# Will this change to a Trainium2 kernel pass its check?

The kernel runs 3 model parts in a row (t5enc, olmod, granited) on the 8 cores of one Trainium2 chip. It is written with Tile and Bass and kept as a source tree under src/, which a build step joins into one file. The check builds it, runs it in the instruction-level simulator with the race detector on, and compares the outputs with a reference. The source before the change passes.

## The change

~~~diff
--- a/src/common/stream.py
+++ b/src/common/stream.py
@@ -42,6 +42,8 @@
             self.log.append(self.nc.sync.dma_start(out=load.part, in_=load.src, **kw).ins.name)
     def payload_sent(self):
         self.nc.gpsimd.nop().then_inc(self.payloads, 1)
+    def payload_soon(self):
+        self.nc.vector.nop().then_inc(self.payloads, 1)
     def vectors(self, name, moves, scattered=None):
         nc, sem = self.nc, self.tc.alloc_semaphore(name)
         tiles = list({id(t): t for t, _, _ in moves}.values())
--- a/src/granited/attn.py
+++ b/src/granited/attn.py
@@ -58,11 +58,11 @@
     a, b = (
         x.rearrange("p (n h t d) -> p d t h n", h=2, t=2, d=2) for x in (mx[0:64, 0:128], L.part[:])
     )
+    L.stream.payload_soon()
     for d in range(2):
         half = mt[64 * d : 64 * d + 64].rearrange("p t (h n) -> p t h n", h=2)
         nc.vector.tensor_tensor(half, a[:, d], b[:, d], op=ALU.add)
     L.ex.gather(("mix", l), L.got["mix", l][:], mt[:].rearrange("p t b -> p (t b)"))
-    L.stream.payload_sent()
 def attend(L, l):
     softmax(L, scores(L))
     transpose_weights(L)
--- a/src/granited/config.py
+++ b/src/granited/config.py
@@ -10,8 +10,8 @@
 KTW = 264
 LANES = {0: 8}
 PIECE = 1024
-O_BEHIND = (4, 0, 0)
-HOLDS = {12: 3, 16: 4, 37: 5, 42: 6, 50: 7, 57: 8, 73: 9, 79: 10, 87: 11, 93: 12, 109: 13, 116: 14}
+O_BEHIND = (6, 0, 0)
+HOLDS = {12: 3, 16: 4, 33: 5, 36: 6, 46: 7, 50: 8, 68: 9, 72: 10, 81: 11, 84: 12, 102: 13, 108: 14}
 SPEC = {
     "g_m": (None, EVERY),
     "w_q": (None, None, EVERY),
--- a/src/granited/mlp.py
+++ b/src/granited/mlp.py
@@ -21,11 +21,11 @@
     side_by_side(nc, outs, columns, range(5, 16), start=False)
     nc.scalar.activation(L.th[:], gu[:, 0:128], ACTF.Tanh, scale=rh)
     nc.vector.scalar_tensor_tensor(L.ga[:], L.th[:], 1.0, gu[:, 0:128], op0=ALU.add, op1=ALU.mult)
+    L.stream.payload_soon()
     nc.vector.scalar_tensor_tensor(L.hid[:], L.ga[:], rr, gu[:, 128:256], op0=ALU.mult, op1=ALU.mult)
     ht = L.ht_ring.tile([128, 128], BF16, "ht")
     nc.vector.transpose(ht[:], L.hid[:].rearrange("p (f t) -> p t f", t=4))
     L.ex.gather(("hid", l), L.got["hid", l][:], ht[:])
-    L.stream.payload_sent()
 def down(L, l):
     y, hid = L.ps.bank("yd"), L.got["hid", l]
     for t in range(2):
--- a/src/granited/residual.py
+++ b/src/granited/residual.py
@@ -29,11 +29,11 @@
     nc = L.nc
     pay = L.pay_ring.tile([128, 64], BF16, "pay")
     half = gain(L.half_gains, L.sent)
+    L.stream.payload_soon()
     for t in range(2):
         s = slice(B * t, B * t + B)
         plus(nc, pay[:, s], y[:, s], half[:, t : t + 1], L.gx[:, s])
     L.ex.gather((kind, l), L.got[kind, l][:], pay[:])
-    L.stream.payload_sent()
     x = L.x_ring.tile([128, 64], F32, "resid")
     plus(nc, x[:], y, 0.5, L.x[:])
     L.x = x
~~~

## Review

The diff adds payload_soon in src/common/stream.py, which increments the semaphore payloads from nc.vector where payload_sent increments it from nc.gpsimd. This read of the whole file asks who waits on payloads, what the counts in HOLDS mean, and which queue carries the held loads.

~~~text
$ cat -n src/common/stream.py | sed -n '1,80p'
1	from contextlib import nullcontext
2	from typing import Any, NamedTuple
3	class Load(NamedTuple):
4	    tile: Any
5	    src: Any
6	    part: Any = None
7	    piece: int | None = None
8	    hold: int = 0
9	    lanes: int = 0
10	class Stream:
11	    LANES = 10
12	    def __init__(self, tc):
13	        self.tc, self.nc = tc, tc.nc
14	        self.ring = [tc.alloc_semaphore(f"lane{n}") for n in range(self.LANES)]
15	        self.lanes, self.lane = self.LANES, -1
16	        self.payloads = tc.alloc_semaphore("payloads")
17	        self.log = []
18	    def run(self, name, loads):
19	        count, done, moves = [0] * self.LANES, {}, []
20	        for load in loads:
21	            self.lanes = load.lanes or self.lanes
22	            lane = self.lane = (self.lane + 1) % self.lanes
23	            moves.append((load, self.ring[lane], count[lane]))
24	            count[lane] += 16
25	            done.setdefault((self.ring[lane], count[lane]), []).append(load.tile)
26	        with self.tc.tile_critical(name=name, done=done) as section:
27	            for load, sem, before in moves:
28	                self._start(load, sem, before)
29	        self.log.append(section.name)
30	    def _start(self, load, sem, before):
31	        sp = self.nc.sync
32	        if load.hold:
33	            sp.wait_ge(self.payloads, load.hold)
34	        if before:
35	            sp.wait_ge(sem, before)
36	        out = load.tile[:] if load.part is None else load.part
37	        kw = {} if load.piece is None else {"max_dma_last_dim": load.piece}
38	        sp.dma_start(out=out, in_=load.src, **kw).then_inc(sem, 16)
39	    def plain(self, *loads):
40	        for load in loads:
41	            kw = {} if load.piece is None else {"max_dma_last_dim": load.piece}
42	            self.log.append(self.nc.sync.dma_start(out=load.part, in_=load.src, **kw).ins.name)
43	    def payload_sent(self):
44	        self.nc.gpsimd.nop().then_inc(self.payloads, 1)
45	    def vectors(self, name, moves, scattered=None):
46	        nc, sem = self.nc, self.tc.alloc_semaphore(name)
47	        tiles = list({id(t): t for t, _, _ in moves}.values())
48	        short = nc.allow_non_contiguous_dma(reason=scattered) if scattered else nullcontext()
49	        with short, self.tc.tile_critical(name=name, done={(sem, 16 * len(moves)): tiles}) as section:
50	            for _, part, src in moves:
51	                nc.scalar.dma_start(out=part, in_=src).then_inc(sem, 16)
52	        self.log.append(section.name)
53	    def own(self, out, src):
54	        self.log.append(self.nc.gpsimd.dma_start(out=out, in_=src).ins.name)
~~~

The read showed _start waits on sp for payloads to reach load.hold (lines 32 to 33) and run wraps the loads in one tile_critical section (lines 26 to 28). From payload_sent and HOLDS in the diff, this grep asks which callers increment payloads in the whole of src/ and where HOLDS and O_BEHIND are used.

~~~text
$ grep -rnE 'payload|HOLDS|O_BEHIND|hold=|tile_critical|Stream\(|\.stream\b' src
src/olmod/down.py:37:    L.stream.payload_sent()
src/olmod/down.py:55:    L.stream.payload_sent()
src/olmod/config.py:27:GATE_UP_HOLDS, DOWN_HOLDS = {6: 1}, (2, 2, 2, 2, 2, 2)
src/olmod/attn.py:57:    L.stream.payload_sent()
src/olmod/loads.py:4:from src.common.stream import Load
src/olmod/loads.py:5:from src.olmod.config import D, DC, DOWN_HOLDS, EARLY, FL, GATE_UP_HOLDS, GU, HD, HL, LANES, NG, NJ, NL, PIECE, SHORT
src/olmod/loads.py:13:    L.stream.vectors("olmod_rows", moves)
src/olmod/loads.py:17:    L.stream.run("olmod_qkv", [Load(t, src, piece=SHORT, lanes=EARLY) for t, src in zip(L.wqkv, srcs)])
src/olmod/loads.py:21:        L.stream.plain(*[Load(None, flat[:, n, :], t, piece=SHORT) for n, t in enumerate(tiles)])
src/olmod/loads.py:29:    L.stream.run(f"olmod_{name}{len(tiles)}", loads)
src/olmod/loads.py:36:    L.stream.run("olmod_wo", [Load(L.wo, by_partition(L.ins["w_o"]), piece=PIECE)])
src/olmod/loads.py:45:            hold = 0 if k else GATE_UP_HOLDS.get(n, 0)
src/olmod/loads.py:46:            loads.append(Load(t, src[2 * (n // 2) + k], t[:, k], piece=PIECE, hold=hold, lanes=LANES))
src/olmod/loads.py:47:    L.stream.run(f"olmod_gate_up{upto}", loads)
src/olmod/loads.py:52:    holds = iter(DOWN_HOLDS)
src/olmod/loads.py:57:        loads.append(Load(t, src, piece=piece, hold=next(holds)))
src/olmod/loads.py:67:    L.stream.run("olmod_down", loads)
src/olmod/residual.py:22:    L.stream.payload_sent()
src/schedule.py:78:        see_all(kit.tc, kit.nc.sync, kit.stream.log, ex.log)
src/common/handover.py:5:    kit.stream.own(own, x[:, bass.ds(kit.rank * width, width)])
src/common/section.py:7:        return self.tc.tile_critical(name=self.name, done=done)
src/common/kit.py:3:from src.common.stream import Stream
src/common/kit.py:7:        self.stream = Stream(tc)
src/common/kit.py:14:        self.arena, self.stream, self.ex, self.const = kit.arena, kit.stream, kit.ex, kit.const
src/common/stream.py:16:        self.payloads = tc.alloc_semaphore("payloads")
src/common/stream.py:26:        with self.tc.tile_critical(name=name, done=done) as section:
src/common/stream.py:33:            sp.wait_ge(self.payloads, load.hold)
src/common/stream.py:43:    def payload_sent(self):
src/common/stream.py:44:        self.nc.gpsimd.nop().then_inc(self.payloads, 1)
src/common/stream.py:49:        with short, self.tc.tile_critical(name=name, done={(sem, 16 * len(moves)): tiles}) as section:
src/common/exchange.py:33:    def arrive(self, key, aps, hold=False):
src/granited/config.py:13:O_BEHIND = (4, 0, 0)
src/granited/config.py:14:HOLDS = {12: 3, 16: 4, 37: 5, 42: 6, 50: 7, 57: 8, 73: 9, 79: 10, 87: 11, 93: 12, 109: 13, 116: 14}
src/granited/mlp.py:28:    L.stream.payload_sent()
src/granited/attn.py:65:    L.stream.payload_sent()
src/granited/loads.py:5:from src.common.stream import Load
src/granited/loads.py:6:from src.granited.config import HOLDS, LANES, LAYERS, O_BEHIND, OWN, PIECE
src/granited/loads.py:29:        if n == O_BEHIND[l]:
src/granited/loads.py:47:            loads.append(Load(t, src, t[:, where], piece=piece, hold=HOLDS.get(n, 0), lanes=LANES.get(n, 0)))
src/granited/loads.py:48:    L.stream.run(f"granited_{l}_{upto}", loads)
(50 lines in all)
~~~

The grep showed one shared Stream (kit.py line 7), payload_sent calls in olmod attn, residual and down as well as two in granited, and holds in olmod and granited loads. Granited residual came from the diff but fell outside the 40 lines. This read, from those results, asks how granited numbers its loads, where O_BEHIND and hold apply.

~~~text
$ cat -n src/granited/loads.py | sed -n '1,75p'
1	from concourse import bass
2	from src.common.base import BF16
3	from src.common.layout import by_tile, span
4	from src.common.rope import angle_moves
5	from src.common.stream import Load
6	from src.granited.config import HOLDS, LANES, LAYERS, O_BEHIND, OWN, PIECE
7	def rows_of(L, l):
8	    rows = {
9	        n: L.ins[n][l].rearrange("(r q t) n -> q r (t n)", r=8, t=4 if n == "w_down" else 2)
10	        for n in ("w_k", "w_v", "w_q", "w_gate", "w_up", "w_down")
11	    }
12	    if l == 0:
13	        for n in ("w_k", "w_v", "w_q"):
14	            rows[n] = L.ins[n][0].rearrange("(q r t) n -> q r (t n)", q=128, r=8)
15	    return rows
16	def quarters(rows, src):
17	    n = rows // 4
18	    return [(span(i, 1, n), src[:, span(i, 1, n)]) for i in range(rows // n)]
19	def tiles(L, l):
20	    ins, rows = L.ins, rows_of(L, l)
21	    k = ins["k_past"][l].rearrange("(i b) o (h s) e -> (b h) i (o s e)", i=2, h=8)
22	    v = ins["v_past"][l].rearrange("(w c) o (h s) e -> (c h) w (o s e)", c=2, h=64)
23	    for n in range(2):
24	        yield f"k{n}", L.k_ring, (1, 2048), [(slice(0, 1), k[:, n : n + 1])]
25	    yield "kv", L.kv_ring, (2, 8, 128), [(0, rows["w_k"]), (1, rows["w_v"])]
26	    yield "q", L.q_ring, (8, 512), quarters(8, rows["w_q"])
27	    yield "v", L.v_ring, (16, 256), quarters(16, v)
28	    for n in range(8):
29	        if n == O_BEHIND[l]:
30	            yield "o", L.o_ring, (16, 256), quarters(16, by_tile(ins["w_o"][l]))
31	        sides = enumerate(("w_gate", "w_up"))
32	        yield f"gu{n}", L.gu_ring, (2, 1, 1024), [(m, rows[w][:, n : n + 1]) for m, w in sides]
33	    for n in range(4):
34	        parts = [(slice(i, i + 1), rows["w_down"][:, 2 * n + i : 2 * n + i + 1]) for i in range(2)]
35	        yield f"d{n}", L.d_ring, (2, 1024), parts
36	def begin(L):
37	    L.w, L.loads = {}, -1
38	    L.in_order = ((l, *tile) for l in range(LAYERS) for tile in tiles(L, l))
39	def until(L, l, upto):
40	    loads = []
41	    while (l, upto) not in L.w:
42	        layer, key, ring, shape, moves = next(L.in_order)
43	        t = L.w[layer, key] = ring.tile([128, *shape], BF16, "w_" + key)
44	        for where, src in moves:
45	            n = L.loads = L.loads + 1
46	            piece = None if key in ("kv", "q", "v", "o") else PIECE
47	            loads.append(Load(t, src, t[:, where], piece=piece, hold=HOLDS.get(n, 0), lanes=LANES.get(n, 0)))
48	    L.stream.run(f"granited_{l}_{upto}", loads)
49	def vectors(L):
50	    split = "l (q t) -> q l t"
51	    gain0 = L.ins["g_a"][0].rearrange("(q j) -> q j", q=128)
52	    moves = angle_moves(L.angles, L.ins, 32, 4)
53	    moves += [(L.gain0, L.gain0[:], gain0), (L.gains, L.gains[:, 1], L.ins["g_m"].rearrange(split, t=2))]
54	    L.stream.vectors("granited_vectors", moves)
55	def own_gains(L):
56	    own = L.ins["g_a"][:, bass.ds(L.kit.rank * OWN, OWN)]
57	    L.stream.own(L.gains[:, 0], own.rearrange("l (q t) -> q l t", t=2))
~~~

The grep showed payload_sent at lines 37 and 55 of src/olmod/down.py, increments from gpsimd on the same semaphore that the changed granited increments from vector. This read asks what orders the last olmod increments.

~~~text
$ cat -n src/olmod/down.py | sed -n '1,70p'
1	from src.common.base import F32, N_CORES
2	from src.common.evacuate import copier
3	from src.common.exchange import SLICES
4	from src.common.layout import span
5	from src.common.matmul import side_by_side
6	from src.common.section import Counters
7	from src.olmod.config import B, FH
8	from src.olmod.rows import column_halves, gain_half, square_half
9	def down_block(L, half, f, q):
10	    for n in range(2):
11	        last = L.nc.tensor.matmul(
12	            L.ps_z[n][q][64 * n : 64 * n + B, :], L.hidt[half][:, f, :], L.wd[half][f][n][q],
13	            start=half == f == 0, stop=half == 1 and f == FH - 1,
14	        )
15	    return last
16	def down(L, blocks):
17	    if blocks[0] == 0:
18	        L.ps_z = [[L.ps.tile([128, 512], F32, "ps_z") for q in range(2)] for n in range(2)]
19	    for f in blocks:
20	        for q in range(2):
21	            down_block(L, 0, f, q)
22	def finish_down(L):
23	    nc, c = L.nc, Counters(L.tc, "down", "summed", "packed")
24	    sums = [*L.ps_z[0], *L.ps_z[1]]
25	    with c.section(summed={2: [L.hidt[1], *L.wd_tiles[1]]}, packed={4: [L.z_mine, *sums]}):
26	        for f in range(FH):
27	            for q in range(2):
28	                last = down_block(L, 1, f, q)
29	                if f == FH - 1:
30	                    c.step(last, "summed")
31	        for n, engine in enumerate((nc.vector, nc.scalar)):
32	            for q in range(2):
33	                c.wait(engine, "summed", q + 1)
34	                here = L.z_mine[:, span(2 * n + q, 1, 512)]
35	                c.step(copier(nc, n)(here, L.ps_z[n][q][64 * n : 64 * n + B, :]), "packed")
36	    L.ex.scatter("z", L.z_all[:], L.z_mine[:], SLICES)
37	    L.stream.payload_sent()
38	def sum_partials(L):
39	    nc, c = L.nc, Counters(L.tc, "sum", "added", "squared", "scaled", "packed")
40	    tiles, ps = column_halves(L, "ps_sum")
41	    eye = L.const.ident
42	    packed = [L.d_mine, L.gains, *L.junk, *tiles]
43	    with c.section(added={1: [L.z_all, eye]}, squared={1: []}, scaled={1: []}, packed={2: packed}):
44	        part = lambda r, n: (eye[:B, :B], L.z_all[:, r, span(n, 1)])
45	        c.step(side_by_side(nc, ps, part, range(N_CORES)), "added")
46	        c.wait(nc.scalar, "added", 1)
47	        c.wait(nc.vector, "added", 1)
48	        for n in range(2):
49	            if n:
50	                c.wait(nc.scalar, "scaled", 1)
51	                c.wait(nc.vector, "squared", 1)
52	            c.step(square_half(L, L.d_mine, ps, n), "packed" if n else "squared")
53	            c.step(gain_half(L, L.d_mine, ps, 1, 1 - n), "packed" if n else "scaled")
54	    L.ex.gather("d", L.d_all[:], L.d_mine[:])
55	    L.stream.payload_sent()
~~~

The grep showed see_all at line 78 of src/schedule.py, which takes the stream log. This read asks in which order the olmod and granited parts run, so that the value of payloads at each held load can be counted.

~~~text
$ cat -n src/schedule.py | sed -n '1,80p'
1	from src.common.handover import keep_rows
2	from src.common.order import see_all
3	from src.common.script import Runner
4	from src.granited import steps as granited
5	from src.granited.config import B as GRANITED_ROWS
6	from src.olmod import steps as olmod
7	from src.olmod.config import B as OLMOD_ROWS
8	from src.olmod.config import HD as NEW_WIDTH
9	from src.olmod.config import NG as NEW_GROUPS
10	from src.t5enc import plan
11	from src.t5enc import steps as t5enc
12	START = """
13	    B6 T0 U0 B1 T1 U1 B1 K0 T2 R0 K1 E0 R1 U2 E1 T3 K2 R2 E2 U3 T4 K3 R3 U4 E3 T5 K4 R4 K5 E4 U5
14	    R5 E5 Q0 V0
15	"""
16	ATTENTION = """
17	    S0 Q2 S1 Q1 P0 V5 S2 V1 P1 V4 S3 V3 P2 S4 V2 P3 S5 A0 Q3 A1 N0 P4 M0 A2 P5 S6 Q4 S7 A3 N1
18	    Q5 P6 M1 S8 A4 Y0 P7 A5 S9 N2 O0 P8 A6 X0 S10 H1 A7 M2 N3 P9 S11 O1
19	"""
20	LAST_ATTENTION = """
21	    A8 M3 A9 N4 P10 Y3 P11 X1 M4 A10 A11 F00 N5 O2 O3 M5
22	"""
23	FIRST_HIDDEN = """
24	    F01 X2 F02 F03 X3 O4 O5 X4 F04 X5
25	"""
26	FEED_FORWARD = """
27	    olmod.allocate olmod.load_qkv G1 D0 olmod.rows J0 G2 Z0 D1 olmod.load_keys:8 J1 G3 Z1 D2 I0
28	    olmod.x W0 olmod.load_keys:9 J2 G4 Z2 D3 I1 W1 olmod.load_keys:10 olmod.turn_x J3 olmod.rotation
29	    G5 Z3 olmod.load_keys:12 olmod.load_values:7 olmod.queries olmod.masks olmod.squares olmod.gain
30	    olmod.tables D4 I2 W2 olmod.new_values D5 I3 olmod.no_keys W3 olmod.no_values
31	    olmod.place_values olmod.load_values:12 olmod.load_output olmod.load_gate_up:2
32	"""
33	KEYS = """
34	    olmod.rotate olmod.keys:0,1,2 olmod.open_scores olmod.keys:3 olmod.norm_qk olmod.keys:4
35	    olmod.place_qk olmod.keys:5 olmod.scores:0 Z4 olmod.keys:6,7 olmod.load_gate_up:3 olmod.scores:1
36	    olmod.keys:8,9 olmod.load_gate_up:4 Z5
37	"""
38	OLMOD = """
39	    keys:10,11 load_gate_up:5 scores:2 load_gate_up:8 t5enc.W4 t5enc.W5 values load_down
40	    granited.allocate mix granited.vectors granited.load_early granited.constants output
41	    granited.own_gains granited.rope residual hidden down settle sum granited.keys:0,0,1,2
42	    result
43	"""
44	GRANITED = """
45	    x load:0 tables first_x project:0 attend:0 out:0
46	    load:1 mlp:0 tables keys:1,0 down:0 next:1 keys:1,1,2,3 project:1 attend:1 out:1
47	    load:2 mlp:1 tables keys:2,0 down:1 next:2 keys:2,1,2,3 project:2 attend:2 out:2
48	    mlp:2 down:2
49	"""
50	def program(kit, t5, ol, gr):
51	    ex, arena = kit.ex, kit.arena
52	    run = Runner({
53	        "t5enc": t5enc.steps(t5),
54	        "olmod": olmod.steps(ol) | {"x": lambda: keep_rows(kit.nc, plan.out_rows(t5, OLMOD_ROWS), ol.xn[:])},
55	        "granited": granited.steps(gr) | {"x": lambda: granited.take_x(gr, ol.res[0:GRANITED_ROWS, :])},
56	    })
57	    t5enc.open_layer(t5)
58	    ol.ss_all = plan.next_landing(t5, 2 * OLMOD_ROWS)
59	    ol.v_new = plan.done_rows(t5, [NEW_GROUPS, NEW_WIDTH])
60	    ol.spare = plan.spare(t5)
61	    run("t5enc", START)
62	    t5enc.late_constants(t5)
63	    with ex.block(plan.block(t5)):
64	        plan.attention_banks(t5)
65	        run("t5enc", ATTENTION)
66	        t5.ring = arena.banks("t5enc last attention")
67	        run("t5enc", LAST_ATTENTION)
68	        t5.ring = arena.banks("t5enc first hidden")
69	        run("t5enc", FIRST_HIDDEN)
70	        t5.ring, t5.down_ring, t5.sums_ring = (arena.banks(f"t5enc {n}") for n in ("ffn", "down", "sums"))
71	        run("t5enc", FEED_FORWARD)
72	        t5.sums_ring = ol.tp
73	        run("t5enc", KEYS)
74	    with ex.block(ol.block):
75	        run("olmod", OLMOD)
76	    with ex.block(gr.block):
77	        run("granited", GRANITED)
78	        see_all(kit.tc, kit.nc.sync, kit.stream.log, ex.log)
79	        run("granited", "finish")
~~~

The reads showed that olmod has four calls of payload_sent while granited's HOLDS begin at 3, with down.py lines 37 and 55 the last olmod increments, and schedule.py runs OLMOD before GRANITED on one Stream. From the semaphore race hazard, this grep asks how the detector decides that different increments can meet one wait.

~~~text
$ grep -rnE 'semaphore.*race|race.*semaphore|SemaphoreRace|different (increment|engine)|unordered (inc|sem)' docs
(library or docs, not printed)
~~~

The read of stream.py showed the wait on sp and the diff changes HOLDS, the counts that numbered loads wait for, and O_BEHIND, which sets the position of tile o among a layer's loads. This read asks which loads the granited load steps put into each section, as steps.py is named in schedule.py line 4.

~~~text
$ cat -n src/granited/steps.py | sed -n '1,80p'
1	from src.common.base import BF16
2	from src.common.constants import LN_EXP, TANH, preload
3	from src.common.evacuate import transposed
4	from src.common.handover import own_columns, store_rows
5	from src.granited import attn, consts, loads, mlp, plan, qkv, residual
6	from src.granited.config import B, OWN
7	def take_x(L, rows):
8	    L.rows = rows
9	    own_columns(L.kit, L.x_own[:], rows, OWN)
10	def project(L, l):
11	    if l == 0:
12	        qkv.project(
13	            L, l, L.xa0, lambda: residual.first_sum_squares(L), lambda: qkv.prep_keys(L, l, (3,))
14	        )
15	    else:
16	        qkv.project(L, l, L.got["xa", l], lambda: residual.sum_squares(L, "xa", l))
17	def attend(L, l):
18	    attn.attend(L, l)
19	    preload(L.nc, TANH)
20	    if l == 0:
21	        consts.halve_gains(L)
22	        residual.load(L)
23	def finish(L):
24	    residual.last(L, L.y)
25	    for t in range(2):
26	        ps = L.ps.tile([B, 128], BF16, "fin")
27	        columns = L.lastx[:, B * t : B * t + B]
28	        transposed(L.nc, L.osb[:, :, t], [columns], L.const.ident[:], ([ps[:]], ps[:]), 1 - t)
29	    got = L.got["last", 0]
30	    L.ex.gather(("last", 0), got[:], L.osb[:].rearrange("b q t -> b (q t)"))
31	    store_rows([L.nc.scalar], L.out, got[:].rearrange("b r n -> b (r n)"))
32	def steps(L):
33	    loads.begin(L)
34	    def down(l):
35	        L.y = mlp.down(L, l)
36	    def keys(l, *groups):
37	        if 0 in groups:
38	            qkv.new_keys(L)
39	        qkv.prep_keys(L, l, groups)
40	    return {
41	        "allocate": lambda: plan.allocate(L),
42	        "constants": lambda: consts.build(L),
43	        "vectors": lambda: loads.vectors(L),
44	        "own_gains": lambda: loads.own_gains(L),
45	        "rope": lambda: consts.rope(L),
46	        "first_x": lambda: residual.first_x(L),
47	        "load_early": lambda: loads.until(L, 0, "q"),
48	        "load": lambda l: loads.until(L, l, "d3"),
49	        "tables": lambda: preload(L.nc, LN_EXP),
50	        "keys": keys,
51	        "project": lambda l: project(L, l),
52	        "attend": lambda l: attend(L, l),
53	        "out": lambda l: residual.send(L, "xm", l, mlp.out_proj(L, l)),
54	        "mlp": lambda l: mlp.gate_up(L, l),
55	        "down": down,
56	        "next": lambda l: residual.send(L, "xa", l, L.y),
57	        "finish": lambda: finish(L),
58	    }
~~~

The diff puts payload_soon before the tensor_tensor adds that read L.part in src/granited/attn.py. This read asks what stands ahead of that nop on the vector queue and whether any of it waits for gpsimd work that follows the last olmod increment.

~~~text
$ cat -n src/granited/attn.py | sed -n '1,75p'
1	from src.common.base import ALU, BF16
2	from src.common.evacuate import halves, scaled
3	from src.common.matmul import side_by_side
4	from src.common.softmax import exps, inverse, minus_max
5	from src.granited.config import B, G, KV
6	def scores(L):
7	    sc = L.ps.bank("sc")
8	    side_by_side(
9	        L.nc,
10	        [sc[32 * j : 32 * j + 32, 0 : KV + 1] for j in range(4)],
11	        lambda i, j: (L.qpad[:, j, 32 * i : 32 * i + 32], L.kt[:, 4 * j + i, 0 : KV + 1]),
12	        range(4),
13	    )
14	    return sc[:, 0 : KV + 1]
15	def softmax(L, sc):
16	    nc, p, st = L.nc, L.p, L.st2
17	    minus_max(nc, st[:, 1:2], [sc])
18	    exps(nc, p[:, 0 : KV + 1], sc, st[:, 1:2], sums=st[:, 2:3])
19	    nc.scalar.copy(L.vnew[0:32, :], L.vn[0:32, 0:128])
20	    inverse(nc, st[:, 3:4], st[:, 2:3])
21	    scaled(nc, L.diag[:], L.const.ident[:], st[:, 3:4])
22	    new = p[:, KV : KV + 1].to_broadcast([128, 32])
23	    nc.vector.scalar_tensor_tensor(L.hotp[:], L.hot[:], st[:, 3:4], new, op0=ALU.mult, op1=ALU.mult)
24	def transpose_weights(L):
25	    nc, pt = L.nc, L.ps.bank("pt")
26	    p4 = L.p[:, 0:KV].rearrange("p (h s) -> p h s", s=4)
27	    d4 = L.diag[:].rearrange("p (v h x) -> p v h x", h=2, x=8)
28	    for s in range(4):
29	        for h in range(2):
30	            out = pt[64 * h : 64 * h + 64, 64 * s : 64 * s + 64]
31	            nc.tensor.matmul(out, p4[:, :, s], d4[:, :, h, :], start=True, stop=True)
32	    pn = L.ps.bank("pn")
33	    nc.tensor.matmul(pn[0:32, 0:128], L.hotp[:], L.const.ident[:], start=True, stop=True)
34	    halves(
35	        L.tc,
36	        lambda s, h: (
37	            L.ptb[s].rearrange("p s (v x) -> p s v x", x=16)[:, :, :, 8 * h : 8 * h + 8],
38	            pt[s, 0:256].rearrange("p (s v x) -> p s v x", s=4, x=8),
39	        ),
40	    )
41	    nc.scalar.copy(L.pnew[0:32, :], pn[0:32, 0:128])
42	def weighted_values(L, l):
43	    nc, vsb, mx = L.nc, L.w[l, "v"], L.ps.bank("mx")
44	    out = mx[:, 0:256].rearrange("p (s v c h g) -> p s v c h g", s=2, c=2, h=2, g=G)
45	    rhs = L.ptb[:].rearrange("p s (v c h g) -> p s v c h g", c=2, h=2, g=G)
46	    for w in range(16):
47	        h, v = divmod(w, 8)
48	        for i in range(2):
49	            first, last = w + i == 0, w + i == 16
50	            if last:
51	                nc.tensor.matmul(mx[0:64, 0:128], L.vnew[:, 0:64], L.pnew[:], start=False, stop=False)
52	            nc.tensor.matmul(
53	                out[:, :, v, :, h], vsb[:, w, 128 * i : 128 * i + 128],
54	                rhs[:, 2 * i : 2 * i + 2, v, :, h], start=first, stop=last,
55	            )
56	    mt = L.mt_ring.tile([128, 2, B], BF16, "mt")
57	    nc.scalar.copy(L.part[:], mx[64:128, 128:256])
58	    a, b = (
59	        x.rearrange("p (n h t d) -> p d t h n", h=2, t=2, d=2) for x in (mx[0:64, 0:128], L.part[:])
60	    )
61	    for d in range(2):
62	        half = mt[64 * d : 64 * d + 64].rearrange("p t (h n) -> p t h n", h=2)
63	        nc.vector.tensor_tensor(half, a[:, d], b[:, d], op=ALU.add)
64	    L.ex.gather(("mix", l), L.got["mix", l][:], mt[:].rearrange("p t b -> p (t b)"))
65	    L.stream.payload_sent()
66	def attend(L, l):
67	    softmax(L, scores(L))
68	    transpose_weights(L)
69	    weighted_values(L, l)
~~~

Line 48 of steps.py shows load:0 to load:2 each end at d3, so O_BEHIND moves no tile between sections, and nothing in attn.py lines 56 to 65 ties the nop to a tile. The docs grep pointed to docs/trainium-docs/programming-models/02-tile.md, lines 135 to 329. From it: may Tile move a nop, and what makes increments race?

~~~text
$ grep -rnE 'nop|traced order|program order|priorit|increments? (of|from|by|on)|two engines|reorder' docs/trainium-docs/programming-models/02-tile.md
(library or docs, not printed)
~~~

Line 110 of that page says Tile keeps dependencies, and the default scheduler lets a ready instruction pass a stalled one; that grep gave no rule on increments of one semaphore from two engines, so this stays open. From it: does this kernel set its own schedule in src/, and which gpsimd work stands between the olmod nops and the granited vector nops?

~~~text
$ grep -rnE 'TileContext|schedul|priorit|linear|see_all|gpsimd\.|add_dep|no_sync|barrier|def send|def gather|keep_order|nop' src
src/olmod/consts.py:20:    L.nc.gpsimd.memset(L.kt_new[:], 0.0)
src/olmod/consts.py:22:    L.nc.gpsimd.memset(L.v_new, 0.0)
src/olmod/qkv.py:23:def send_squares(L):
src/olmod/qkv.py:46:    nc.gpsimd.dma_start(out=L.v_dram[:, :], in_=L.vn[:])
src/olmod/qkv.py:48:    nc.gpsimd.dma_start(out=L.v_new[0:128:SG, :, :], in_=src)
src/main.py:5:from src.schedule import program
src/main.py:14:        tc.manual_schedule(),
src/schedule.py:2:from src.common.order import see_all
src/schedule.py:78:        see_all(kit.tc, kit.nc.sync, kit.stream.log, ex.log)
src/common/stream.py:44:        self.nc.gpsimd.nop().then_inc(self.payloads, 1)
src/common/stream.py:54:        self.log.append(self.nc.gpsimd.dma_start(out=out, in_=src).ins.name)
src/common/order.py:7:def see_all(tc, engine, *groups):
src/common/order.py:8:    nop = engine.nop()
src/common/order.py:11:            after(tc, nop, name, "wait here, not at the exit")
src/common/constants.py:19:    nc.gpsimd.memset(out, 0.0)
src/common/constants.py:20:    nc.gpsimd.affine_select(
src/common/exchange.py:28:    def send(self, key, dst, src, pattern=SLOTS, how="repeat"):
src/common/exchange.py:29:        inc = self.cc.remote_dma_broadcast_einops(dst, src, remote_sem=self._sem(key), **{how: pattern})
src/common/exchange.py:37:    def gather(self, key, dst, src, pattern=SLOTS):
src/common/exchange.py:60:            self.nc.gpsimd.memset(t[0:1, 0:1], 0.0)
src/common/norms.py:8:    nc.gpsimd.tensor_scalar(out, sums, 1.0 / width, eps, ALU.mult, ALU.add)
src/common/norms.py:9:    nc.gpsimd.tensor_tensor(out, out, minus_half, ALU.pow)
src/granited/plan.py:55:def sending(L, z):
src/granited/residual.py:28:def send(L, kind, l, y):
src/t5enc/down.py:20:        mark = L.nc.gpsimd.memset(out_view(L, i)[0:1, 0, 0:1], 0.0)
src/t5enc/stats.py:21:        L.nc.gpsimd.tensor_tensor(total, part[:, 0:n], part[:, n : 2 * n], ALU.add)
src/t5enc/steps.py:17:    nc.gpsimd.memset(L.mhalf[:], -0.5)
src/t5enc/steps.py:18:    L.kit.rank = nc.gpsimd.partition_id()
src/t5enc/steps.py:26:        L.nc.gpsimd.memset(ssq[:], 0.0)
src/t5enc/wo.py:26:def send_xy(L, i):
~~~

The grep showed manual_schedule at src/main.py line 14, so traced order likely holds on each engine, and after olmod's nops gpsimd runs the own DMA (stream.py line 54, called from handover.py line 5). This read of the diff's residual.py asks which engines consume x_own and whether vector waits for them.

~~~text
$ cat -n src/granited/residual.py | sed -n '1,60p'
1	from src.common.base import ALU, BF16, F32
2	from src.common.evacuate import plus, times
3	from src.common.exchange import ONE_ROW
4	from src.common.layout import blocks, every
5	from src.common.matmul import flip_by_matmul
6	from src.common.norms import row_sums, squares, two_summands
7	from src.granited.config import B, LAYERS
8	ORDER = [(which, l) for l in range(LAYERS) for which in (1, 0)]
9	def x_tile(xa, j):
10	    return xa[:, j // 2, B * (j % 2) : B * (j % 2) + B]
11	def pick_rows(L, by_column, scale, out):
12	    junk = L.junk_ring.tile([128, B], F32, "junk")
13	    L.nc.vector.scalar_tensor_tensor(
14	        junk[:], by_column, scale, L.stack32[:], op0=ALU.mult, op1=ALU.mult, accum_out=out
15	    )
16	def gain(table, n):
17	    which, l = ORDER[n]
18	    return table[:, which, l if which else l + 1, :]
19	def next_gx(L):
20	    halves = lambda t: t[:].rearrange("q (t b) -> q t b", t=2)
21	    times(L.nc, halves(L.gx), halves(L.x), gain(L.gains, L.sent).unsqueeze(2).to_broadcast([128, 2, B]))
22	def load(L):
23	    ps = L.ps.bank("x0")
24	    flip_by_matmul(L.nc, blocks(ps, 2, B), every(L.x_own, 2), L.const.ident[0:B, 0:B])
25	    L.x, L.sent = L.x_ring.tile([128, 64], F32, "resid"), 0
26	    L.nc.vector.tensor_copy(L.x[:], ps[:, 0:64])
27	    next_gx(L)
28	def send(L, kind, l, y):
29	    nc = L.nc
30	    pay = L.pay_ring.tile([128, 64], BF16, "pay")
31	    half = gain(L.half_gains, L.sent)
32	    for t in range(2):
33	        s = slice(B * t, B * t + B)
34	        plus(nc, pay[:, s], y[:, s], half[:, t : t + 1], L.gx[:, s])
35	    L.ex.gather((kind, l), L.got[kind, l][:], pay[:])
36	    L.stream.payload_sent()
37	    x = L.x_ring.tile([128, 64], F32, "resid")
38	    plus(nc, x[:], y, 0.5, L.x[:])
39	    L.x = x
40	    L.sent += 1
41	    times(nc, L.sq[:], x[:], x[:])
42	    ps = L.ps.bank("sq")
43	    row_sums(nc, ps[0:1, 0:B], L.const.ones[:, 0:1], blocks(L.sq, 2, B))
44	    row = L.row_ring.tile([1, 2 * B], BF16, "row")
45	    two_summands(nc.vector, row[:, 0:B], row[:, B : 2 * B], ps[0:1, 0:B])
46	    L.ex.gather((kind + "_ss", l), L.got[kind + "_ss", l][:], row[:], ONE_ROW)
47	    if L.sent < len(ORDER) - 1:
48	        next_gx(L)
49	def last(L, y):
50	    plus(L.nc, L.lastx[:], y, 0.5, L.x[:])
51	def sum_squares(L, kind, l):
52	    ss, rows = L.ps.bank("ss"), L.got[kind + "_ss", l]
53	    row_sums(L.nc, ss[:, 0:B], L.const.ones[0:8, :], blocks(rows, 2, B))
54	    return ss[:, 0:B]
55	def first_x(L):
56	    nc, ps = L.nc, L.ps.bank("xt")
57	    flip_by_matmul(nc, blocks(ps, 16, B), every(L.rows, 16), L.const.ident[0:B, 0:B])
58	    times(
59	        nc,
60	        L.xa0[:].rearrange("p r (t b) -> p (r t) b", b=B),
~~~

The read showed x_own is consumed in load (line 24), which steps.py line 22 calls in attend:0 after attn.attend, while first_x reads L.rows; those lines give no order of the first vector nop after olmod's last gpsimd nop. This read of qkv.py, imported in steps.py line 5, asks whether project:0 or the keys step does gpsimd work or an exchange that vector waits for.

~~~text
$ cat -n src/granited/qkv.py | sed -n '1,80p'
1	from src.common.base import ALU, BF16
2	from src.common.evacuate import halves, scaled, transposed
3	from src.common.matmul import accumulate, side_by_side
4	from src.common.norms import by_exp
5	from src.granited.config import B, D, E, KTW, KV
6	from src.granited.residual import pick_rows, x_tile
7	def new_keys(L):
8	    L.kt = L.kt_ring.tile([128, 16, KTW], BF16, "kt")
9	def prep_keys(L, l, groups):
10	    for grp in groups:
11	        dst = L.kt[:, :, 0:KV].rearrange("p b (h s) -> p b h s", s=32)
12	        for half in range(2):
13	            ps = L.pk.tile([128, 4, 16, 8], BF16, "ktp")
14	            first = 8 * grp + 4 * half
15	            at = [(s, i) for s in range(4) for i in range(2)]
16	            outs = [ps[64 * i : 64 * i + 64, s].rearrange("p b h -> p (b h)") for s, i in at]
17	            keys = [L.w[l, f"k{i}"][:, 0, E * (first + s) : E * (first + s) + E] for s, i in at]
18	            bank = outs, ps[:].rearrange("p s b h -> p b h s")
19	            transposed(L.nc, dst[:, :, :, first : first + 4], keys, L.const.ident[:], bank, 1 - half)
20	def project(L, l, xa, sums, before_queries=None):
21	    nc, kt = L.nc, L.kt
22	    kvp, wkv = L.ps.bank("kvp"), L.w[l, "kv"]
23	    def quarter(c, n):
24	        j = 4 * c + n
25	        return x_tile(xa, j), wkv[:, :, j // 2, E * (j % 2) : E * (j % 2) + E]
26	    side_by_side(nc, [kvp[32 * n : 32 * n + 32, 0:128] for n in range(4)], quarter, range(4))
27	    by_exp(nc, L.r[:], sums(), L.eps[:], D, L.lr[:])
28	    pick_rows(L, L.r[:], 1.0, L.st[:, 5:6])
29	    scaled(nc, L.kvs[:], kvp[:, 0:128], L.st[:, 5:6])
30	    if before_queries:
31	        before_queries()
32	    qp, wq = L.ps.bank("qp"), L.w[l, "q"]
33	    for t in range(2):
34	        at = [256 * (j % 2) + 128 * t for j in range(16)]
35	        pairs = [(wq[:, j // 2, at[j] : at[j] + 128], x_tile(xa, j)) for j in range(16)]
36	        accumulate(nc, qp[:, 32 * t : 32 * t + 32], pairs)
37	    nc.vector.scalar_tensor_tensor(
38	        L.qt[:].rearrange("p (t b) -> p t b", t=2),
39	        qp[:, 0:64].rearrange("p (t b) -> p t b", t=2),
40	        E**-0.5,
41	        L.r[:].unsqueeze(1).to_broadcast([128, 2, B]),
42	        op0=ALU.mult,
43	        op1=ALU.mult,
44	    )
45	    kr, L.vn = L.ps.bank("kr"), L.ps.bank("vn")
46	    nc.tensor.matmul(kr[0:64, 0:32], L.kvs[:, 0:64], L.stack[:], start=True, stop=True)
47	    nc.scalar.copy(L.knew[0:64, :], kr[0:64, 0:32])
48	    qr = L.ps.bank("qr")
49	    qr4 = qr[:, 0:128].rearrange("p (b t d) -> p b t d", t=2, d=2)
50	    for d in range(2):
51	        out = qr4[:, :, :, d].rearrange("p b t -> p t b")
52	        nc.tensor.matmul(out, L.rot[:, d, :], L.qt[:], start=True, stop=True)
53	    nc.tensor.matmul(kr[:, 64:96], L.rot[:, 0, :], L.knew[:], start=True, stop=True)
54	    twice = L.kvs[:, 64:128].unsqueeze(1).to_broadcast([128, 2, E])
55	    nc.tensor.matmul(L.vn[0:32, 0:128], L.stack[:], twice, start=True, stop=True)
56	    halves(
57	        L.tc,
58	        lambda s, h: (
59	            L.qpad[s].rearrange("p j (i x) -> p j i x", x=40)[:, :, :, 4 * h : 4 * h + 4],
60	            qr[s, 64 * h : 64 * h + 64].rearrange("p (j i g) -> p j i g", j=4, i=4),
61	        ),
62	    )
63	    halves(L.tc, lambda s, h: (kt[s, :, KV : KV + 1], kr[s, 64 + 16 * h : 80 + 16 * h].unsqueeze(2)))
~~~

The qkv.py lines answer that project and prep_keys issue no gpsimd call and no exchange directly; by_exp itself (line 27) was not read, nor was src/common/exchange.py around ex.block. The open hazard is whether gpsimd's last olmod increment precedes vector's first granited one. What does the check report on the changed kernel?

## Verdict

1. The change moves granited's increments of payloads from gpsimd to vector, ahead of the gathers, moves tile o behind gu5, and shifts HOLDS. 2. Memory: load:0 to load:2 end at d3 (steps.py 48), so o stays in load:0; no section's tile set changes. 3. Deadlock: 40 loads a layer (loads.py 19-35). Hold 5 is at load 33, hold 6 at 36; layer 0's o is at 24 to 27, so attend:0 and out:0 get their weights first. Hold 11 at 81 is met in mlp:1, traced before keys:2,0; manual_schedule (main.py 14) likely keeps that order. 4. Semaphore: olmod still increments from gpsimd (olmod/down.py 37 and 55, olmod/attn.py 57, olmod/residual.py 22). Before, gpsimd's order alone ordered every increment. Now the fifth comes from vector in attend:0, while sp waits for 3 and 4 at loads 12 and 16. 5. The nop at down.py 55 follows the d gather; nothing ties the nop to a tile, so data from that gather does not order it. first_x reads L.rows, x_own is read in attend:0 after attn.attend (steps.py 18 to 22), and qkv.py 20-63 shows no gpsimd call. v is loads 8 to 11, before the first held load. No line read orders vector's increment after gpsimd's fourth, so different increments can meet the wait for 4. 6. Open: by_exp and ex.block in exchange.py were not read and could add an order. The semaphore race weighs most.

Forecast: semaphore race.

## The check

~~~text
tile_stack_t5enc_olmod_granited.py: 50 modules, 2237 lines
E   concourse.bass_interp.WorkerRaceCondition: Worker process crashed during simulation: 1 (exit code 1), 2 (exit code 1), 3 (exit code 1), 4 (exit code 1), 5 (exit code 1), 6 (exit code 1), 7 (exit code 1), 8 (exit code 1)
E   Worker 1 raised bass_rust.SemaphoreRace: DVE (I-6032) increments semaphore 111:payloads from 4 to 5 and is not ordered after SP (I-5751)'s wait for it >= 4, which can be met by Pool (I-5655) (incremented it to 4) and also by this update: on hardware the wait may pass after either.
E   (The other workers' errors are in this exception's `raised`, and on stderr.)
1 failed
~~~

## Finding the cause

The check answered: vector's increment from 4 to 5 is not ordered after SP's wait for 4, which Pool's increment also meets. The grep had listed payload_sent at src/olmod/attn.py line 57 as one Pool increment. This read asks which vector work stands before it and whether a vector nop there could wait for a held load.

~~~text
$ cat -n src/olmod/attn.py | sed -n '20,70p'
20	            L.nc.tensor.matmul(ps[32 * t : 32 * t + 32, :], a, b, start=True, stop=False)
21	def scores(L, rnd):
22	    last = rnd == NR - 1
23	    for k, ps in enumerate(L.ps_s):
24	        for t in range(NT):
25	            g = NT * rnd + t
26	            cols = L.kt[g][:, 4 * k : 4 * k + 4, :] if k < 4 else L.kt_new[:, g]
27	            L.nc.tensor.matmul(ps[32 * t : 32 * t + 32, :], L.qm[:, rnd, t, :], cols, start=False, stop=last)
28	def softmax(L):
29	    minus_max(L.nc, L.shift[:], [ps[:] for ps in L.ps_s], SCALE, L.mx[:])
30	    for k, ps in enumerate(L.ps_s):
31	        e = L.e[:, 512 * k : 512 * k + (512 if k < 4 else 128)]
32	        exps(L.nc, e, ps[:], L.shift[:], SCALE, L.sums[:, k : k + 1])
33	def transpose_weights(L):
34	    perm = L.perm[:].rearrange("p s t i -> p (s t i)")
35	    for j0, j1 in ((0, 8), (8, NJ1)):
36	        ps = L.tp.tile([128, j1 - j0, PAIRS], BF16, "tp")
37	        bank = [ps[:, j, :] for j in range(j1 - j0)], ps[:]
38	        transposed(L.nc, L.et[:, j0:j1, :], blocks(L.e, NJ1)[j0:j1], perm, bank)
39	def denominators(L):
40	    inverse(L.nc, L.den[:], L.sums[:])
41	    ps = L.ps.tile([128, PAIRS], F32, "ps_den")
42	    column_to_rows(L.nc, ps[:], [L.den[:]], L.perm_f[:].rearrange("p s t i -> p (s t i)"))
43	    L.nc.vector.tensor_copy(L.rden[:], ps[:])
44	def weighted_values(L, g):
45	    if g == 0:
46	        L.ps_mix = L.ps.tile([128, PAIRS], F32, "ps_mix")
47	    cols = slice(g * GP, (g + 1) * GP)
48	    v = [*blocks(L.vc[g], NJ, HD), L.v_new[:, g, :]]
49	    accumulate(L.nc, L.ps_mix[:, cols], [(v[j], L.et[:, j, cols]) for j in range(NJ1)])
50	def mix_to_rows(L):
51	    by_head = lambda t: t[:].rearrange("p (b h) -> p h b", h=HL)
52	    times(L.nc, L.mixt[:], by_head(L.ps_mix), by_head(L.rden))
53	    ps = L.tp.tile([B, HL, HD], BF16, "tp")
54	    bank = [ps[:, h, :] for h in range(HL)], ps[:].rearrange("b h e -> b (h e)")
55	    transposed(L.nc, L.a_mine[:], [L.mixt[:, h, :] for h in range(HL)], L.const.ident[:], bank)
56	    L.ex.gather("a", L.a_all[:], L.a_mine[:])
57	    L.stream.payload_sent()
~~~

Those lines answer that the first nop follows rows and values work, and show no gate_up or down tile before it. The grep had listed src/olmod/residual.py line 22 as the second olmod increment. This read asks what vector runs before that nop and whether any of it reads a held tile.

~~~text
$ cat -n src/olmod/residual.py | sed -n '1,45p'
1	from src.common.base import BF16, F32, N_CORES
2	from src.common.evacuate import copier, plus, scaled, transposed
3	from src.common.handover import store_rows
4	from src.common.layout import every, every_in_blocks, span
5	from src.common.matmul import side_by_side
6	from src.olmod.config import B, DC, GU
7	from src.olmod.rows import bf16_rows, column_halves, norm_of, rows_out
8	HALF = DC // 2
9	def output_projection(L):
10	    chunks = every(L.a_all[:].rearrange("b r n -> b (r n)"), DC)
11	    for half in range(2):
12	        here = span(half, 1, HALF)
13	        ps = L.tp.tile([128, HALF, B], BF16, "tp")
14	        bank = [ps[:, k, :] for k in range(HALF)], ps[:]
15	        transposed(L.nc, L.mt_all[:, here, :], chunks[here], L.const.ident[:B, :B], bank, half)
16	    _, ps = column_halves(L, "ps_y")
17	    side_by_side(
18	        L.nc, ps, lambda c, n: (L.mt_all[:, c, :], L.wo[:, c, 128 * n : 128 * (n + 1)]), range(DC)
19	    )
20	    rows_out(L, ps, 0, L.b_mine)
21	    L.ex.gather("b", L.b_all[:], L.b_mine[:])
22	    L.stream.payload_sent()
23	def residual_on_pe(L):
24	    L.ps_x1 = [L.ps.tile([128, HALF, B], F32, "ps_x1") for _ in range(2)]
25	    for c, chunk in enumerate(every_in_blocks(L.xn, GU)):
26	        L.nc.tensor.matmul(
27	            L.ps_x1[c // 8][:, c % 8, :], chunk, L.const.ident[:B, :B],
28	            start=c % 8 == 0, stop=False, skip_group_check=True,
29	        )
30	def first_residual(L):
31	    nc = L.nc
32	    chunks = every_in_blocks(L.a_all[:].rearrange("b r n -> b (r n)"), GU)
33	    norm_of(L, L.r_a[:], L.b_all, L.ss_a[:])
34	    nc.vector.tensor_copy(L.a_all[:], bf16_rows(L.b_all))
35	    scaled(nc, L.diag[:], L.const.ident_f[:B, :B], L.r_a[:])
36	    for half in range(2):
37	        here, ps = span(half, 1, HALF), L.ps_x1[half]
38	        for k, chunk in enumerate(chunks[here]):
39	            nc.tensor.matmul(ps[:, k, :], chunk, L.diag[:], start=False, stop=True, skip_group_check=True)
40	        copier(nc, half)(L.x1t[:, here, :], ps[:])
41	def first_residual_rows(L):
42	    plus(L.nc, L.x1n[:], bf16_rows(L.b_all), L.r_a[:], L.xn[:].rearrange("b (r n) -> b r n", r=N_CORES))
43	def second_residual(L):
44	    norm_of(L, L.ss_m[:], L.d_all, L.ss_m[:])
45	    plus(L.nc, L.res[:].rearrange("b (r n) -> b r n", r=N_CORES), bf16_rows(L.d_all), L.ss_m[:], L.x1n[:])
~~~

Those lines answer that vector work before the second nop reads rows and PSUM, while wo (line 18) feeds the matmuls and carries no hold in the grep of loads.py line 36. From the check's name SemaphoreRace: what does the library say frees two increments from this error, and does one engine's order suffice?

~~~text
$ grep -rnE 'SemaphoreRace|can be met by|increments? .*(same engine|one engine|ordered)' lib/concourse
(library or docs, not printed)
~~~

By the error's own name alone: what do the chip and Tile pages say frees a wait from two increments that meet it?

~~~text
$ grep -rnE SemaphoreRace docs
(nothing)
~~~

The two greps showed the error's class in race_detector.pyi line 42 and no text of its rule, so that question stays without a printed answer; the source before the change, with every increment on gpsimd in the printed lines, passed. The trial asks whether payload_sent on vector gives all the increments one engine's order and lets the check pass.

The message names DVE's increment of payloads from 4 to 5, which no order puts after SP's wait for 4; Pool's increment to 4 also meets that wait. Olmod's four calls of payload_sent (olmod/attn.py 57, olmod/residual.py 22, olmod/down.py 37 and 55) count to 4 on Pool. Granited's attend:0 makes the fifth increment. The diff's payload_soon in granited/attn.py moved it to DVE, while the first four stayed on Pool. SP waits for 3 and 4 at granited loads 12 and 16 (HOLDS). If DVE came first, its increment would stand in for Pool's fourth. Before the change Pool made all of them in its own order. Increments of one semaphore by one engine again restore that order; the change keeps granited's early signals, so olmod's should move to DVE.

~~~diff
--- a/src/common/stream.py
+++ b/src/common/stream.py
@@ -41,7 +41,7 @@
             kw = {} if load.piece is None else {"max_dma_last_dim": load.piece}
             self.log.append(self.nc.sync.dma_start(out=load.part, in_=load.src, **kw).ins.name)
     def payload_sent(self):
-        self.nc.gpsimd.nop().then_inc(self.payloads, 1)
+        self.nc.vector.nop().then_inc(self.payloads, 1)
     def payload_soon(self):
         self.nc.vector.nop().then_inc(self.payloads, 1)
     def vectors(self, name, moves, scattered=None):
~~~

The check likely passes: DVE would make the increments to 1 through 4 and those of granited in one order, so no second engine can meet SP's waits. The remaining risk is a held load of olmod that starts earlier than before and meets an access that Pool's later signal had covered.

~~~text
tile_stack_t5enc_olmod_granited.py: 50 modules, 2237 lines
Relative error of output 0 in the simulator: 4.475e-03
Relative error of output 1 in the simulator: 6.725e-03
Relative error of output 2 in the simulator: 7.580e-03
1 passed
~~~

## Why

The change gave the semaphore payloads increments from two engines. Olmod's four calls of payload_sent (src/olmod/attn.py 57, src/olmod/residual.py 22, src/olmod/down.py 37 and 55) still counted to 4 on gpsimd, while payload_soon in src/granited/attn.py made the fifth on vector. The check stopped with SemaphoreRace: DVE's increment from 4 to 5 was not ordered after SP's wait for 4, which Pool's increment or this one could meet. The passing run changed one line, putting payload_sent on nc.vector; the new HOLDS, O_BEHIND and the places of payload_soon stayed, so these alone did not make the check fail.

In these runs, payloads failed when gpsimd made its first four increments and vector the fifth, and held when one engine made them all: gpsimd before the change, vector after the patch.

Read before the verdict: src/common/stream.py:1-80, src/granited/loads.py:1-75, src/olmod/down.py:1-70, src/schedule.py:1-80, src/granited/steps.py:1-80, src/granited/attn.py:1-75, src/granited/residual.py:1-60, src/granited/qkv.py:1-80.
